# Will this change to a Trainium2 kernel pass its check?

The kernel runs 4 model parts in a row (aimv2, gmlpb, mamba370, rnnt) on the 8 cores of one Trainium2 chip. It is written with Tile and Bass and kept as a source tree under src/, which a build step joins into one file. The check builds it, runs it in the instruction-level simulator with the race detector on, and compares the outputs with a reference. The source before the change passes.

## The change

~~~diff
--- a/src/aimv2/attention.py
+++ b/src/aimv2/attention.py
@@ -102,7 +102,7 @@
         columns = vectors.turn(k, k.bank[1:3])
         lane, c = turned[2]
         lane.hold(nc.tensor, c)
-        warm(k, k.bank[3], 9)
+        warm(k, k.bank[3], 7)
         finished(k, "goff", *added[2:])
         finished(k, ["wsum", "wdiag", "prow"], (k.pe, counts[3]))
         finished(k, "wposT", *turned[2:])
--- a/src/aimv2/dense.py
+++ b/src/aimv2/dense.py
@@ -51,7 +51,7 @@
         counts = [first_sums(k, 0, bank, cols=cols, late=(gate_up.GROUPS[-1][0], ready[-1])) for bank, cols in pieces]
         sums = gate_up.later(k, 0, (k.bank[1], k.bank[2]))
         ready = dense_in.norm_in(k, [(lambda i=i, p=p: first_out(k, 0, *p, counts[i]), p[1]) for i, p in enumerate(pieces)], k.bank[4])
-        k.stream.issue("wout1")
+        k.stream.issue("down11")
         nc.scalar.preload_act_table_set(GELU)
         left = gate_up.later_out(k, 0, (k.bank[1], k.bank[2]), sums)
         k.io[0].hold(nc.tensor, rows)
--- a/src/aimv2/down.py
+++ b/src/aimv2/down.py
@@ -15,13 +15,10 @@
 def first_sums(k, *args, **kwargs):
     Feed(first_pieces(k, *args, **kwargs)).drain()
     return k.pe.n
-def first_part(k, bank):
-    finished(k, ["x1_0", "x1p"], (k.dve, k.dve(k.nc.vector.tensor_tensor(k["x1p"][:], bank[0:ABC, :], k["x1_0"][:, 512:1024], ALU.add))))
 def first_out(k, n, bank, cols=slice(0, 512), count=None):
     k.pe.hold(k.nc.vector, count)
     place = slice(512 * n + cols.start, 512 * n + cols.stop)
-    x = k["x1p"][:, cols] if n else k["x1_0"][:, place]
-    c = k.dve(k.nc.vector.tensor_tensor(k["y0_0"][:, place], bank[0:ABC, cols], x, ALU.add))
+    c = k.dve(k.nc.vector.tensor_tensor(k["y0_0"][:, place], bank[0:ABC, cols], k["x1_0"][:, place], ALU.add))
     finished(k, "y0_0", (k.dve, c))
     return c
 def rest_sums(k, bank, lo, hi):
--- a/src/aimv2/plan.py
+++ b/src/aimv2/plan.py
@@ -39,7 +39,6 @@
     "hid": (W + 32768, [128, 22, OWN], BF16),
     "sg0": (W + 39808, [128, 3, OWN], BF16),
     "sg1": (W + 40768, [128, 3, OWN], BF16),
-    "x1p": (W + 39808, [ABC, 512], F32),
     "dth": (W + 15488, [128, 5, D], BF16),
     "dpart": (W + 39808, [128, 5, D], F32),
     "xo_0": (W + 59136, [ABC, DIM], BF16),
--- a/src/common/outputs.py
+++ b/src/common/outputs.py
@@ -24,16 +24,15 @@
             k.nc.sync.dma_start(out=to, in_=fro)
 def gather_early(k, after):
     with k.tc.issue_after(after.ins):
-        return gather(k, ("y1_all", 768, 512, _tokens(k["y1"], ABC)))
-def store_early(k, y1):
+        return gather(k, ("y1_all", 768, 512, _tokens(k["y1"], ABC)), ("y0_all", 768, 1024, _tokens(k["y0_0"], ABC)))
+def store_early(k, y1, y0):
     mark = k.nc.dram_tensor("mark", [1, 16], BF16)
-    with k.tc.issue_after(k.nc.sync.dma_start(out=mark[:, :], in_=k["recv5_1"][0:1, 0, 0, 0:16]).ins):
+    with k.tc.issue_after(k.nc.sync.dma_start(out=mark[:, :], in_=k["recv5_1"][0:1, 0, 0:16]).ins):
         store(k, k.outs[1], y1[:])
+        store(k, k.outs[0][0:768, :], y0[:])
 def late(k, after):
     with k.tc.issue_after(after.ins):
-        y0, y2, rest, y3 = gather(k, ("y0_all", 768, 1024, _tokens(k["y0_0"], ABC)), ("y2_all", 512, 1024, _tokens(k["y2"], AB)),
-                                  ("y0_rest", 512, 1024, _last(k["y0_1"])), ("y3_all", 480, 512, _halves(k["y3"])))
-    store(k, k.outs[0][0:768, :], y0[:])
+        y2, rest, y3 = gather(k, ("y2_all", 512, 1024, _tokens(k["y2"], AB)), ("y0_rest", 512, 1024, _last(k["y0_1"])), ("y3_all", 480, 512, _halves(k["y3"])))
     store(k, k.outs[2], y2[:])
     store(k, k.outs[0][768:1280, :], rest[:])
     store(k, k.outs[3], y3[:], by=None)
--- a/src/common/vectors.py
+++ b/src/common/vectors.py
@@ -2,13 +2,13 @@
 from src.common.arena import CONST, RECV
 from src.common.dims import BF16, F32, SEQ
 from src.common.pe import flip, flip_out
-FIRST = {"gmlpb_g_a0": 0, "gmlpb_b_a0": 4, "mamba370_g_a": 8, "mamba370_g_o": 16, "taps": 18, "rnnt_g_m": 34, "rnnt_b_m": 38, "rnnt_b_mup": 42,
-         "rnnt_b_in": 58, "rnnt_b_o": 70, "aimv2_g_m": 74}
-ROWS = 82
+FIRST = {"gmlpb_g_a0": 0, "gmlpb_b_a0": 4, "mamba370_g_a": 8, "mamba370_g_o": 16, "taps": 32, "rnnt_g_m": 48, "rnnt_b_m": 52, "rnnt_b_mup": 56,
+         "rnnt_b_in": 72, "rnnt_b_o": 84, "aimv2_g_m": 88, "own_g_o": 96}
+ROWS = 98
 DT_BIAS, A_LOG, SKIP, B_S = slice(0, 4), slice(4, 8), slice(8, 10), slice(10, 202)
 PLAN = {
     "rows": (CONST + 3488, [ROWS, 128], BF16),
-    "cols": (CONST + 1280, [128, ROWS], F32),
+    "cols": (CONST + 768, [128, ROWS], F32),
     "urows": (CONST + 4032, [14, 128], BF16),
     "ucols": (CONST + 4384, [128, 14], F32),
     "brows": (RECV + 10240, [65, 202], BF16),
@@ -30,7 +30,9 @@
     for row, cols in ((0, slice(0, 128)), (32, slice(0, 64)), (64, slice(64, 128))):
         k.pool(nc.gpsimd.memset(k["blhs"][row:row + 1, cols], 1.0))
     for name, lo in FIRST.items():
-        if name != "taps":
+        if name == "own_g_o":
+            lane.dma(start(out=rows[lo:lo + 2, :], in_=ins["mamba370_g_o"][bass.ds(pid * 256, 256)].rearrange("(k p) -> k p", p=128)))
+        elif name != "taps":
             src = ins[name].rearrange("(k p) -> k p", p=128)
             lane.dma(start(out=rows[lo:lo + src.shape[0], :], in_=src))
     taps, lo = ins["mamba370_taps"], FIRST["taps"]
--- a/src/gmlpb/dense_out.py
+++ b/src/gmlpb/dense_out.py
@@ -1,5 +1,5 @@
 from src.aimv2 import gate_up
-from src.aimv2.down import first_part, first_pieces, release, rest_out, rest_sums
+from src.aimv2.down import first_out, release, rest_out, rest_sums
 from src.common.dims import ABC, ALU, LN_EXP
 from src.common.pe import Feed, warm
 from src.common.section import behind, finished, section
@@ -20,6 +20,9 @@
                 for i in range(2):
                     half = slice(64 * i, 64 * i + 64)
                     dve.hold(nc.tensor, dve(nc.vector.tensor_tensor(prod[half, tiles], k["recv3_1"][half].rearrange("p (j i) t -> p i j t", i=2)[:, i], u[half, tiles], ALU.mult)))
+            if g == 0:
+                dve.hold(nc.sync)
+                k.stream.issue("down12")
             for t in range(4 * g, 4 * g + 4):
                 mm = nc.tensor.matmul(k.bank[5][0:ABC, :], prod[:, t, :], k[f"wout{t // 6}"][:, t % 6, :], start=False, stop=t == 11)
         c = pe(mm)
@@ -30,19 +33,17 @@
         pe.hold(nc.vector, c)
         added = dve(nc.vector.tensor_tensor(y[:], k.bank[5][0:ABC, :], k["y0_0"][:, 0:512], ALU.add))
         finished(k, "y1", (dve, added))
-        first = Feed(first_pieces(k, 1, k.bank[7], 0, 16))
-        first.take(8)
+        k.first.take(8)
         sent = norm_in(k, added, k.bank[6])
         finished(k, "send4", (dve, sent))
         dve.hold(nc.tensor, multiplied)
         copied = turned(k, added, k.bank[1])
         finished(k, "y1T", (k.act, copied))
-        first.drain()
+        k.first.drain()
         summed = pe.n
         rest = Feed(rest_sums(k, k.bank[0], 0, 8))
         rest.drain()
-        pe.hold(nc.vector, summed)
-        first_part(k, k.bank[7])
+        first_out(k, 1, k.bank[7], count=summed)
         summed = pe.n
         release(k, 0)
         last = warm(k, k.bank[4], 1, 64)
--- a/src/gmlpb/plan.py
+++ b/src/gmlpb/plan.py
@@ -8,7 +8,7 @@
     "y1": (W + 15552, [ABC, DIM], BF16),
     "wposT": (W + 20480, [128, CORES, T], BF16),
     "goff": (W + 41728, [128, 2, T], F32),
-    "wsum": (CONST + 1632, [ABC, CORES], F32),
+    "wsum": (CONST + 4448, [ABC, CORES], F32),
     "wdiag": (W + 51200, [ABC + 1, CORES, ABC], BF16),
     "brow": (W + 47872, [128, HALF], BF16),
     "gxn": (W + 50976, [ABC, DIM], BF16),
--- a/src/gmlpb/spatial.py
+++ b/src/gmlpb/spatial.py
@@ -1,5 +1,7 @@
 from src.aimv2 import gate_up
+from src.aimv2.down import first_pieces
 from src.common.dims import ALU
+from src.common.pe import Feed
 from src.common.section import behind, finished, section
 from src.gmlpb.config import parts
 from src.mamba370.weights import tap_diagonals
@@ -17,7 +19,7 @@
                     if not started:
                         started = True
                         pe.hold(nc.sync, pe(mm))
-                        k.stream.issue("down10")
+                        k.stream.issue("wout1")
                 pe.hold(nc.vector, pe(mm))
                 out, off = (t.rearrange("p (c t) -> p c t", c=4) for t in (ps[:, 0:384], k["goff"][:, q, 384 * th:384 * th + 384]))
                 copied.append((k.dve, k.dve(nc.vector.scalar_tensor_tensor(k[f"send3_{q}"][:, 4 * th:4 * th + 4, :], out, k["ucols"][:, 12 + q:13 + q], off, ALU.mult, ALU.add))))
@@ -30,7 +32,8 @@
         tap_diagonals(k)
         k.dve.hold(nc.tensor, copied[1][1])
         sums = gate_up.later(k, 2, k.bank[0:2])
-        pe.hold(nc.sync, sums[0])
-        k.stream.issue("down11")
         gate_up.later_tanh(k, 2, k.bank[0], sums[0])
+        k.first = Feed(first_pieces(k, 1, k.bank[7]))
+        k.first.take(4)
+        finished(k, "bank7", (pe, sums[1]))
 
--- a/src/main.py
+++ b/src/main.py
@@ -18,8 +18,6 @@
         "mamba370_dt_bias": (EIGHT,),
         "mamba370_a_log": (EIGHT,),
         "mamba370_skip": (EIGHT,),
-        "mamba370_g_o": (EIGHT,),
-        "mamba370_w_o": (EIGHT, None),
         "rnnt_h0": (EIGHT, None),
     }
 def tile_stack_aimv2_gmlpb_mamba370_rnnt_kernel(tc, ins, outs):
--- a/src/mamba370/loads.py
+++ b/src/mamba370/loads.py
@@ -6,8 +6,10 @@
 def _pg(k):
     return [((ALL, ALL, slice(0, 256)), k.ins["mamba370_w_u"][:, 2048:2304].rearrange("(k p) n -> p k n", p=128)),
             ((ALL, ALL, slice(256, 260)), k.ins["mamba370_w_dt"].rearrange("(k p) n -> p k n", p=128))]
-def _out(k):
-    return [(ALL, k.ins["mamba370_w_o"].rearrange("(f p) n -> p f n", p=128))]
+def _out(h):
+    return lambda k: [(ALL, k.ins["mamba370_w_o"][1024 * h:1024 * h + 1024, 0:512].rearrange("(k p) n -> p k n", p=128))]
+def _own(k):
+    return [(ALL, k.ins["mamba370_w_o"][bass.ds(k.core * 256, 256), 512:1024].rearrange("(f p) n -> p f n", p=128))]
 W_IN = [("wzv", [128, 2, 8, 256], _zv), ("wpg", [128, 8, 260], _pg), ("wf", [128, 4, 772], None)]
-W_OUT = [("mwo", [128, 2, 1024], _out)]
+W_OUT = [*[(f"mwo{h}", [128, 8, 512], _out(h)) for h in range(2)], ("mwos", [128, 2, 512], _own)]
 
--- a/src/mamba370/mix.py
+++ b/src/mamba370/mix.py
@@ -45,9 +45,9 @@
         s.mark(f"R{h}", k.pe, last)
     def finish(self, f):
         k, s = self.k, self.s
-        gated = k[f"gated{f}"][:].rearrange("p c l -> p (c l)")
+        send = k[f"send5_{f}"][:].rearrange("p c l -> p (c l)")
         s.need(k.nc.vector, f"R{2 * f}", f"R{2 * f + 1}", f"Uz{f}")
-        for out, mix, gate in zip(cores(gated), time(self.acc[f][:]), cores(k["zs"][:, f, :])):
+        for out, mix, gate in zip(cores(send), time(self.acc[f][:]), cores(k["zs"][:, f, :])):
             last = k.nc.vector.tensor_tensor(out, mix, gate, ALU.mult)
         s.mark(f"F{f}", k.dve, last)
 
--- a/src/mamba370/own.py
+++ b/src/mamba370/own.py
@@ -1,7 +1,8 @@
-from src.common.dims import AB, ALU, BF16, CORES
+from src.common.dims import AB, ACT, ALU, BF16, CORES
 from src.common.pe import flip, flip_out, mm
 from src.common.norms import rstd
 from src.common.section import finished
+from src.common.vectors import column
 from src.mamba370.config import INNER
 def norm_in(k, ready, bank):
     nc, dve, act, y, st = k.nc, k.dve, k.act, k["y1"], k["mstats"]
@@ -17,14 +18,37 @@
     view, c = flip(k, bank, k["y1"][0:AB, :], AB, 4)
     k.pe.hold(k.nc.scalar, c)
     return k.act(k.nc.scalar.copy(k["y1T"][:], view))
-def scale(k, bank):
+def gains(k, tiles, engine, lane):
+    for t in tiles:
+        w, g = k[f"mwo{t // 8}"][:, t % 8], column(k, "mamba370_g_o", 16)[:, t:t + 1]
+        last = engine.activation(w, w, ACT.Copy, scale=g) if engine is k.nc.scalar else engine.tensor_scalar(w, w, g, None, ALU.mult)
+    return lane, lane(last)
+def squares(k):
+    nc, (m0, m1) = k.nc, (k[f"recv5_{f}"] for f in range(2))
+    first = k.act(nc.scalar.activation(k["sq"][:, 0], m0[:], ACT.Square))
+    return first, k.dve(nc.vector.tensor_tensor(k["sq"][:, 1], m1[:], m1[:], ALU.mult))
+def scale(k, squared, bank):
+    for f, lane in enumerate((k.act, k.dve)):
+        lane.hold(k.nc.tensor, squared[f])
+        for c in range(CORES):
+            last = mm(k, bank[:, 0:AB], k["ones"][:], k["sq"][:, f, c, :], f == c == 0, f == 1 and c == CORES - 1)
+    return rstd(k, k["mrs"][:], bank[:, 0:AB], [(k.pe, k.pe(last))], 1 / INNER)
+def w_out(k, bank):
+    out = _tiles(bank)
+    for f in range(2):
+        for c in range(CORES):
+            for t in range(4):
+                tile = 2 * c + f
+                last = mm(k, out[:, t], k[f"mwo{tile // 8}"][:, tile % 8, 128 * t:128 * t + 128], k[f"recv5_{f}"][:, c, :], f == c == t == 0, f == 1 and c == 7)
+        if f:
+            k.pe(last)
+        yield
+    for h in range(2):
+        k.stream.release(f"mwo{h}", k.pe, k.pe.n)
+def add_up(k, piece, bank):
+    out = _tiles(bank)[:, 2 * piece:2 * piece + 2]
     for c in range(CORES):
-        last = mm(k, bank[:, 0:AB], k["ones"][:], k["recv5_1"][:, c, 2, :], c == 0, c == CORES - 1)
-    return rstd(k, k["mrs"][:], bank[:, 0:AB], [(k.pe, k.pe(last))], 1 / INNER)
-def add_up(k, piece, bank):
-    out = _tiles(bank)[:, 2 * (piece % 2):2 * (piece % 2) + 2]
-    for c in range(CORES):
-        last = mm(k, out, k["ident"][:], k[f"recv5_{piece}"][:, c, 0:2, :], piece % 2 == c == 0, c == CORES - 1)
+        last = mm(k, out, k["ident"][:], k[f"recvb_{piece}"][:, c, :, :], piece == c == 0, c == CORES - 1)
     return k.pe(last)
 def _tiles(bank):
     return bank[:, 0:4 * AB].rearrange("p (t a) -> p t a", t=4)
--- a/src/mamba370/partial.py
+++ b/src/mamba370/partial.py
@@ -1,35 +1,26 @@
-from src.common.dims import ACT, ALU
+from src.common.dims import ALU
 from src.common.vectors import column
-PIECES = ((0, 1), (2, 3), (4, 5), (6, 7))
-BANKS = ((1, "Uz1"), (2, "Uz0"), (5, "X2"), (7, "vd"), (3, "F0"), (6, "X3"), (4, "F1"), (1, "O0"))
+BANKS = ((3, "F0"), (6, "X3"), (4, "F1"), (1, "Uz1"))
 class Partial:
     def __init__(self, k, s):
         self.k, self.s = k, s
     def gain(self):
         k, nc = self.k, self.k.nc
-        k.stream.ready(nc.vector, "mwo")
+        k.stream.ready(nc.vector, "mwos")
         for f in range(2):
-            last = nc.vector.tensor_scalar(k["mwo"][:, f], k["mwo"][:, f], column(k, "mamba370_g_o", 2)[:, f:f + 1], None, ALU.mult)
+            last = nc.vector.tensor_scalar(k["mwos"][:, f], k["mwos"][:, f], column(k, "own_g_o", 2)[:, f:f + 1], None, ALU.mult)
         self.s.mark("wo", k.dve, last)
-    def product(self, t, *features):
+    def product(self, t):
         k, s, nc = self.k, self.s, self.k.nc
         number, reader = BANKS[t]
         s.need(nc.tensor, "wo", reader)
-        for f in features:
+        for f in range(2):
             s.need(nc.tensor, f"F{f}")
-            last = nc.tensor.matmul(k.bank[number][:], k["mwo"][:, f, 128 * t:128 * t + 128], k[f"gated{f}"][:].rearrange("p c l -> p (c l)"), start=f == 0, stop=f == 1)
+            last = nc.tensor.matmul(k.bank[number][:], k["mwos"][:, f, 128 * t:128 * t + 128], k[f"send5_{f}"][:].rearrange("p c l -> p (c l)"), start=f == 0, stop=f == 1)
         s.mark(f"Y{t}", k.pe, last)
     def out(self, t, engine, lane):
         k, s = self.k, self.s
         s.need(engine, f"Y{t}")
         copy = engine.copy if engine is k.nc.scalar else engine.tensor_copy
-        s.mark(f"O{t}", lane, copy(k[f"send5_{t // 2}"][:, :, t % 2, :], k.bank[BANKS[t][0]][:].rearrange("p (c l) -> p c l", c=8)))
-    def square(self, f):
-        k, s = self.k, self.s
-        s.need(k.nc.scalar, f"F{f}", "L3")
-        s.mark(f"Q{f}", k.act, k.nc.scalar.activation(k[f"msq{f}"][:], k[f"gated{f}"][:], ACT.Square))
-    def squares(self):
-        k, s = self.k, self.s
-        s.need(k.nc.vector, "Q0", "Q1")
-        s.mark("Q", k.dve, k.nc.vector.tensor_tensor(k["send5_1"][:, :, 2, :], k["msq0"][:], k["msq1"][:], ALU.add))
+        s.mark(f"O{t}", lane, copy(k[f"sendb_{t // 2}"][:, :, t % 2, :], k.bank[BANKS[t][0]][:].rearrange("p (c l) -> p c l", c=8)))
 
--- a/src/mamba370/plan.py
+++ b/src/mamba370/plan.py
@@ -32,18 +32,15 @@
     "th1": (W + 1024, [128, T], BF16),
     "th2": (W + 2048, [128, T], BF16),
     "th3": (W + 3072, [128, T], BF16),
-    "gated0": (EXTRA + 6144, [128, CORES, AB], BF16),
-    "gated1": (EXTRA + 7168, [128, CORES, AB], BF16),
-    "msq0": (W + 30720, [128, CORES, AB], BF16),
-    "msq1": (W + 31744, [128, CORES, AB], BF16),
-    "send5_0": (W + 24576, [128, CORES, 2, AB], BF16),
-    "send5_1": (W + 26624, [128, CORES, 3, AB], BF16),
-    "send5_2": (W, [128, CORES, 2, AB], BF16),
-    "send5_3": (W + 2048, [128, CORES, 2, AB], BF16),
-    "recv5_0": (RECV, [128, CORES, 2, AB], BF16),
-    "recv5_1": (RECV + 2048, [128, CORES, 3, AB], BF16),
-    "recv5_2": (RECV + 5120, [128, CORES, 2, AB], BF16),
-    "recv5_3": (RECV + 12800, [128, CORES, 2, AB], BF16),
+    "send5_0": (EXTRA + 6144, [128, CORES, AB], BF16),
+    "send5_1": (EXTRA + 7168, [128, CORES, AB], BF16),
+    "recv5_0": (RECV + 12800, [128, CORES, AB], BF16),
+    "recv5_1": (RECV + 13824, [128, CORES, AB], BF16),
+    "sendb_0": (W, [128, CORES, 2, AB], BF16),
+    "sendb_1": (W + 2048, [128, CORES, 2, AB], BF16),
+    "recvb_0": (RECV, [128, CORES, 2, AB], BF16),
+    "recvb_1": (RECV + 2048, [128, CORES, 2, AB], BF16),
+    "sq": (W + 26624, [128, 2, CORES, AB], BF16),
     "y2": (W + 22528, [AB, DIM], BF16),
     "y1T": (W + 19712, [128, 4, AB], BF16),
     "mrs": (W + 6144, [128, AB], F32),
--- a/src/mamba370/sequence.py
+++ b/src/mamba370/sequence.py
@@ -1,10 +1,9 @@
-from src.aimv2.down import first_out, first_pieces
 from src.common.lanes import Steps
-from src.common.pe import Feed, warm
+from src.common.pe import warm
 from src.common.section import behind, finished, section
-from src.mamba370 import link, steps
+from src.mamba370 import link, own, steps
 from src.mamba370.mix import Mix
-from src.mamba370.partial import PIECES, Partial
+from src.mamba370.partial import Partial
 from src.mamba370.project import Project, in_order
 from src.rnnt.loads import biases
 EXP = "exp_and_others"
@@ -16,7 +15,7 @@
         p, mix, part = Project(k, s), Mix(k, s, bank[5:7]), Partial(k, s)
         in_order(k, s)
         s.need(nc.sync, "in4")
-        k.stream.issue("rup0")
+        k.stream.issue("rin1")
         rows = biases(k, k.io[0])
         p.dense("3", bank[1])
         steps.sizes(k, s, bank[7])
@@ -35,7 +34,6 @@
         p.evac("1", *act)
         p.conv("2", bank[3])
         steps.rows_out(k, s, bank[7])
-        part.gain()
         p.conv("3", bank[4])
         p.tanh("2")
         mix.spread(0)
@@ -83,39 +81,27 @@
         mix.join(2)
         mix.far(3)
         mix.product(2)
-        tail = Feed(first_pieces(k, 1, bank[0], 16))
-        s.need(nc.tensor, "behind")
-        tail.take(3)
         p.silu("z0")
         mix.finish(0)
-        part.square(0)
-        for t in range(4):
-            part.product(t, 0)
         mix.join(3)
         mix.product(3)
         mix.finish(1)
-        tail.drain()
-        summed = k.pe.n
-        part.square(1)
+        part.gain()
+        gained = [own.gains(k, tiles, *engine) for tiles, engine in ((range(0, 5), dve), (range(10, 14), act))]
         for t in range(4):
-            part.product(t, 1)
-        part.out(0, *dve)
-        part.out(1, *act)
-        part.squares()
-        part.out(2, *dve)
-        part.out(3, *act)
-        for t in range(4, 8):
-            part.product(t, 0, 1)
+            part.product(t)
             part.out(t, *(act if t % 2 else dve))
-        first_out(k, 1, bank[0], count=summed)
+        gained += [own.gains(k, tiles, *engine) for tiles, engine in ((range(5, 10), dve), (range(14, 16), act))]
+        for h in range(2):
+            finished(k, f"mwo{h}", *gained)
         finished(k, "pre", s.at["C0"])
         finished(k, "u", s.at["K1"])
         finished(k, [f"th{n}" for n in range(4)], s.at["Uz0"])
         finished(k, "bmd", (k.io[0], rows))
-        for i, tiles in enumerate(PIECES):
-            finished(k, f"send5_{i}", *[s.at[f"O{t}"] for t in tiles], *([s.at["Q"]] if i == 1 else []))
-        k.stream.release("mwo", *s.at["Y7"])
+        for f in range(2):
+            finished(k, f"send5_{f}", s.at[f"F{f}"])
+            finished(k, f"sendb_{f}", s.at[f"O{2 * f}"], s.at[f"O{2 * f + 1}"])
+        k.stream.release("mwos", *s.at["Y3"])
         behind(k)
-        s.need(nc.tensor, "O3")
         warm(k, k.bank[7], 1)
 
--- a/src/rnnt/last.py
+++ b/src/rnnt/last.py
@@ -4,7 +4,7 @@
 from src.common.section import behind, finished, section
 from src.mamba370 import own
 from src.rnnt import drive, loop, mlp
-LOADS = {2: "rdn0", 5: "rdn1"}
+LOADS = {0: "rup0", 2: "rup1", 4: "rdn0", 6: "rdn1"}
 def last(k):
     nc = k.nc
     with section(k, "last"):
@@ -13,14 +13,14 @@
         state = loop.first(k, k.bank[5])
         drive.biases(k, state)
         first_n = loop.early(k, state)
-        k.pe.hold(nc.sync, first_n)
-        k.stream.issue("rup1")
         padded = k.pool(nc.gpsimd.memset(k["trC"][:], 0.0))
-        own.add_up(k, 0, k.bank[2])
-        scale = own.scale(k, k.bank[3])
-        summed = own.add_up(k, 1, k.bank[2])
+        squared = own.squares(k)
+        product = Feed(own.w_out(k, k.bank[2]))
+        product.take()
+        scale = own.scale(k, squared, k.bank[3])
+        product.drain()
         nc.scalar.preload_act_table_set(SIGMOID)
-        ready = own.add(k, scale, k.bank[2], summed, "y2T0")
+        ready = own.add(k, scale, k.bank[2], k.pe.n, "y2T0")
         driven = drive.drive(k, ready)
         k.pool.hold(nc.vector, padded)
         at, rest = {}, Feed(rest_sums(k, k.bank[0], 8, 22))
@@ -31,7 +31,7 @@
             if i in (0, 4):
                 at["rows"] = own.rows(k, at.get("second", ready), k.bank[2], f"y2T{i // 4}")
             if i in (1, 2):
-                at["sums"] = own.add_up(k, i + 1, k.bank[3])
+                at["sums"] = own.add_up(k, i - 1, k.bank[3])
             if i:
                 rest.take(1)
             if i == 7:
--- a/src/schedule.py
+++ b/src/schedule.py
@@ -11,16 +11,17 @@
 from src.rnnt.last import last
 from src.rnnt import loads as rnnt_loads
 LOADS = [*gmlpb_loads.POSITION, *aimv2_loads.FIRST, mamba_loads.W_IN[0], gmlpb_loads.W_OUT[0], *mamba_loads.W_IN[1:], *aimv2_loads.DOWN[0],
-         *gmlpb_loads.W_IN, gmlpb_loads.W_OUT[1], *aimv2_loads.DOWN[1][:2], *mamba_loads.W_OUT, aimv2_loads.DOWN[1][2], *rnnt_loads.GATES[2:],
+         *gmlpb_loads.W_IN, *aimv2_loads.DOWN[1][:2], gmlpb_loads.W_OUT[1], aimv2_loads.DOWN[1][2], *mamba_loads.W_OUT, *rnnt_loads.GATES[2:],
          *rnnt_loads.GATES[:2], *rnnt_loads.DENSE]
 SLOT = [*range(14), 1,
         0, 14, 2, 3,
         4, 5, 6,
         7, 0, 2,
-        8, 9, 10,
-        13, 11,
-        2, 12, 7, 14,
-        1, 8, 0, 3, 9]
+        8, 9,
+        10, 11,
+        13, 12, 0,
+        2, 7, 1, 14,
+        10, 3, 4, 8, 0]
 def run(k):
     attention(k)
     turn = "R e S t -> S e R t"
@@ -34,11 +35,10 @@
     arrived = k.nc.gpsimd.tensor_copy(k["ghalf"][0:1, 0:1], k["recv4"][0:1, 0, 0, 0:1])
     early = outputs.gather_early(k, arrived)
     sequence(k)
-    part = lambda i: (k[f"recv5_{i}"][:], k[f"send5_{i}"][:], "R p S q l -> S p R q l")
-    exchange.send(k, part(0), part(1))
-    arrived = k.nc.gpsimd.tensor_copy(k["ghalf"][0:1, 1:2], k["recv5_1"][0:1, 0, 0, 0:1])
+    exchange.send(k, *[(k[f"recv5_{f}"][:], k[f"send5_{f}"][:], "R p S l -> S p R l") for f in range(2)])
+    arrived = k.nc.gpsimd.tensor_copy(k["ghalf"][0:1, 1:2], k["recv5_1"][0:1, 0, 0:1])
     with k.tc.issue_after(arrived.ins):
-        exchange.send(k, part(2), part(3))
+        exchange.send(k, *[(k[f"recvb_{i}"][:], k[f"sendb_{i}"][:], "R p S q l -> S p R q l") for i in range(2)])
     outputs.store_early(k, *early)
     last(k)
     outputs.late(k, arrived)
~~~

## Review

Which load takes which slot before the change?

~~~text
$ cat -n src/schedule.py | sed -n '1,70p'
1	from src.aimv2 import loads as aimv2_loads
2	from src.aimv2.attention import attention
3	from src.aimv2.dense import dense
4	from src.common import exchange, outputs
5	from src.common.dims import ABC
6	from src.gmlpb import loads as gmlpb_loads
7	from src.gmlpb.dense_out import dense_out
8	from src.gmlpb.spatial import spatial
9	from src.mamba370 import loads as mamba_loads
10	from src.mamba370.sequence import sequence
11	from src.rnnt.last import last
12	from src.rnnt import loads as rnnt_loads
13	LOADS = [*gmlpb_loads.POSITION, *aimv2_loads.FIRST, mamba_loads.W_IN[0], gmlpb_loads.W_OUT[0], *mamba_loads.W_IN[1:], *aimv2_loads.DOWN[0],
14	         *gmlpb_loads.W_IN, gmlpb_loads.W_OUT[1], *aimv2_loads.DOWN[1][:2], *mamba_loads.W_OUT, aimv2_loads.DOWN[1][2], *rnnt_loads.GATES[2:],
15	         *rnnt_loads.GATES[:2], *rnnt_loads.DENSE]
16	SLOT = [*range(14), 1,
17	        0, 14, 2, 3,
18	        4, 5, 6,
19	        7, 0, 2,
20	        8, 9, 10,
21	        13, 11,
22	        2, 12, 7, 14,
23	        1, 8, 0, 3, 9]
24	def run(k):
25	    attention(k)
26	    turn = "R e S t -> S e R t"
27	    exchange.send(k, (k["recv1a"][:], k["send1a"][:], turn), (k["recv1b"][:], k["send1b"][:], turn))
28	    dense(k)
29	    exchange.send(k, (k["recv2"][0:ABC], k["gvn"][:].rearrange("p (s f) -> p s f", s=8), "R t S f -> S t R f"))
30	    spatial(k)
31	    exchange.send(k, *[(k[f"recv3_{q}"][:], k[f"send3_{q}"][:], "R f S t -> S f R t") for q in range(2)])
32	    dense_out(k)
33	    exchange.send(k, (k["recv4"][:], k["send4"][:], "R p q l -> S p R q l"))
34	    arrived = k.nc.gpsimd.tensor_copy(k["ghalf"][0:1, 0:1], k["recv4"][0:1, 0, 0, 0:1])
35	    early = outputs.gather_early(k, arrived)
36	    sequence(k)
37	    part = lambda i: (k[f"recv5_{i}"][:], k[f"send5_{i}"][:], "R p S q l -> S p R q l")
38	    exchange.send(k, part(0), part(1))
39	    arrived = k.nc.gpsimd.tensor_copy(k["ghalf"][0:1, 1:2], k["recv5_1"][0:1, 0, 0, 0:1])
40	    with k.tc.issue_after(arrived.ins):
41	        exchange.send(k, part(2), part(3))
42	    outputs.store_early(k, *early)
43	    last(k)
44	    outputs.late(k, arrived)
~~~

src/schedule.py lines 13 to 23 pair LOADS with SLOT. What do issue, ready and release in src/common/stream.py wait on and count?

~~~text
$ cat -n src/common/stream.py | sed -n '1,44p'
1	from src.common.arena import RING, SLOT, SLOTS
2	from src.common.lanes import Lane
3	from src.common.section import finished
4	class Stream:
5	    def __init__(self, k, loads, slots):
6	        self.k, self.loads, self.next = k, loads, 0
7	        self.lane = [Lane(k.tc, f"slot{s}") for s in range(SLOTS + 1)]
8	        self.slot = {load[0]: s for load, s in zip(loads, slots, strict=True)}
9	        self.holder, self.freed = {}, set()
10	        self.credit, self.arrival = {}, {}
11	        k.lanes += self.lane
12	        k.loose |= set(self.lane)
13	    def restart(self):
14	        self.credit, self.arrival = {}, {}
15	    def take(self, engine):
16	        name, shape, _ = self.loads[self.next]
17	        s = self.slot[name]
18	        old = self.holder.get(s)
19	        assert old is None or old in self.freed, f"{name} would overwrite {old}, which is still in use"
20	        for lane, count in self.credit.pop(s, ()):
21	            lane.hold(engine, count)
22	        self.holder[s] = name
23	        self.next += 1
24	        return self.k.place(name, RING + SLOT * s, shape)
25	    def issue(self, upto):
26	        k = self.k
27	        while upto not in self.holder.values() or self.holder[self.slot[upto]] != upto:
28	            name, _, parts = self.loads[self.next]
29	            t, lane = self.take(k.nc.sync), self.lane[self.slot[name]]
30	            for where, src in parts(k):
31	                lane.dma(k.nc.sync.dma_start(out=t[where], in_=src))
32	            self.arrival[name] = lane.n
33	            finished(k, name, (lane, lane.n))
34	    def ready(self, engine, *names):
35	        for name in names:
36	            if name in self.arrival:
37	                self.lane[self.slot[name]].hold(engine, self.arrival[name])
38	    def release(self, name, lane, count, last=True):
39	        s = self.slot[name]
40	        arrived = [(self.lane[s], self.arrival[name])] if name in self.arrival else []
41	        finished(self.k, name, *arrived, (lane, count))
42	        if last:
43	            self.credit[s] = ((lane, count),)
44	            self.freed.add(name)
~~~

src/common/stream.py shows that take asserts the old holder is freed, that issue runs forward until the named load, and that release keeps one credit per slot. What do finished, behind and section order in src/common/section.py?

~~~text
$ cat -n src/common/section.py | sed -n '1,31p'
1	from contextlib import contextmanager
2	@contextmanager
3	def section(k, name):
4	    for lane in k.lanes:
5	        lane.restart()
6	    k.stream.restart()
7	    k.used, k.early, done = {}, {}, {}
8	    with k.tc.tile_critical(name=name, done=done):
9	        yield
10	        ends = [(lane, lane.n) for lane in k.lanes if lane.n and lane not in k.loose]
11	        for tensor_name, tensor in k.used.items():
12	            for lane, count in k.early.get(tensor_name, ends):
13	                done.setdefault((lane.sem, count), []).append(tensor[:])
14	        for lane in k.lanes:
15	            if lane.n:
16	                done.setdefault((lane.sem, lane.n), [])
17	    k.used = None
18	def finished(k, names, *at):
19	    last = {}
20	    for lane, count in at:
21	        last[lane] = max(count, last.get(lane, 0))
22	    at = tuple(last.items())
23	    for n in [names] if isinstance(names, str) else names:
24	        k.early[n] = at
25	def behind(k):
26	    t = k["scrap"]
27	    k.dve(k.nc.vector.memset(t[0:1, 0:1], 0.0))
28	    k.act(k.nc.scalar.copy(t[32:33, 0:1], k["eps"][32:33, :]))
29	    if k.pool.n:
30	        k.pool.hold(k.nc.gpsimd)
31	        k.pool(k.nc.gpsimd.memset(t[64:65, 0:1], 0.0))
~~~

src/common/section.py line 24 makes the last finished call for a name the one that counts. This look at src/mamba370/plan.py asks which Mamba tiles lie near W + 24576 to W + 31744 and how recv5 and send5 are placed.

~~~text
$ cat -n src/mamba370/plan.py | sed -n '1,53p'
1	from src.common.arena import CONST, EXTRA, RECV
2	from src.common.arena import WORK as W
3	from src.common.dims import AB, BF16, CORES, F32
4	from src.mamba370.config import DIM, T
5	PLAN = {
6	    "dtap": (W + 41856, [128, 16, 128], BF16),
7	    "dskip": (W + 45952, [128, 2, 128], BF16),
8	    "hn": (W + 16896, [AB, 512], BF16),
9	    "mjunk": (W + 17920, [AB, 512], BF16),
10	    "send4": (W + 18944, [128, 4, AB], BF16),
11	    "mstats": (W + 64896, [128, 8], F32),
12	    "recv4": (RECV + 8704, [128, CORES, 4, AB], BF16),
13	    "mhT": (W + 20448, [128, 4, T], BF16),
14	    "pre": (W + 24544, [128, 4, 516], BF16),
15	    "u": (W + 28672, [128, 4, T], BF16),
16	    "zs": (W + 9728, [128, 2, T], BF16),
17	    **{n: (CONST + 2688 + 64 * i, [128, 4, 4], F32) for i, n in enumerate(("xb", "ab", "da", "runp"))},
18	    "parts": (CONST + 3744, [128, 4, 12], BF16),
19	    "runt": (CONST + 3840, [128, 4, 4], F32),
20	    "run3": (W + 47872, [12, T], BF16),
21	    "runc": (W + 51968, [128, 4, 4], F32),
22	    "dtc": (W + 52032, [128, 4, 4], F32),
23	    "vd": (W + 52096, [128, 4, 4, 64], BF16),
24	    "gt": (W + 54144, [128, 1280], BF16),
25	    "fd0": (W + 56704, [128, 1280], BF16),
26	    "fd1": (W + 16896, [128, 1280], BF16),
27	    "lt0": (W + 59264, [128, 1280], BF16),
28	    "lt1": (W + 61824, [128, 1280], BF16),
29	    "dg0": (W + 6144, [128, 4, 128], F32),
30	    "dg1": (W + 49920, [128, 4, 128], F32),
31	    "th0": (W, [128, T], BF16),
32	    "th1": (W + 1024, [128, T], BF16),
33	    "th2": (W + 2048, [128, T], BF16),
34	    "th3": (W + 3072, [128, T], BF16),
35	    "gated0": (EXTRA + 6144, [128, CORES, AB], BF16),
36	    "gated1": (EXTRA + 7168, [128, CORES, AB], BF16),
37	    "msq0": (W + 30720, [128, CORES, AB], BF16),
38	    "msq1": (W + 31744, [128, CORES, AB], BF16),
39	    "send5_0": (W + 24576, [128, CORES, 2, AB], BF16),
40	    "send5_1": (W + 26624, [128, CORES, 3, AB], BF16),
41	    "send5_2": (W, [128, CORES, 2, AB], BF16),
42	    "send5_3": (W + 2048, [128, CORES, 2, AB], BF16),
43	    "recv5_0": (RECV, [128, CORES, 2, AB], BF16),
44	    "recv5_1": (RECV + 2048, [128, CORES, 3, AB], BF16),
45	    "recv5_2": (RECV + 5120, [128, CORES, 2, AB], BF16),
46	    "recv5_3": (RECV + 12800, [128, CORES, 2, AB], BF16),
47	    "y2": (W + 22528, [AB, DIM], BF16),
48	    "y1T": (W + 19712, [128, 4, AB], BF16),
49	    "mrs": (W + 6144, [128, AB], F32),
50	    "mpart": (W + 6400, [128, 4, AB], F32),
51	    "y2T0": (W + 7424, [128, 4, AB], BF16),
52	    "y2T1": (W + 8192, [128, 4, AB], BF16),
53	}
~~~

This look at src/mamba370/sequence.py asks what the old section does in order.

~~~text
$ cat -n src/mamba370/sequence.py | sed -n '8,87p'
8	from src.mamba370.project import Project, in_order
9	from src.rnnt.loads import biases
10	EXP = "exp_and_others"
11	def sequence(k):
12	    nc, bank = k.nc, k.bank
13	    act, dve = (nc.scalar, k.act), (nc.vector, k.dve)
14	    with section(k, "mamba_sequence"):
15	        s = Steps(k)
16	        p, mix, part = Project(k, s), Mix(k, s, bank[5:7]), Partial(k, s)
17	        in_order(k, s)
18	        s.need(nc.sync, "in4")
19	        k.stream.issue("rup0")
20	        rows = biases(k, k.io[0])
21	        p.dense("3", bank[1])
22	        steps.sizes(k, s, bank[7])
23	        p.evac("3", *dve)
24	        p.dense("2", bank[2])
25	        steps.logs(k, s, bank[7])
26	        nc.scalar.preload_act_table_set(EXP)
27	        p.dense("0", bank[0])
28	        p.evac("2", *dve)
29	        steps.softplus(k, s)
30	        steps.run(k, s, bank[7])
31	        p.dense("1", bank[1], "E3")
32	        p.evac("0", *act)
33	        steps.parts(k, s, bank[7])
34	        steps.rows(k, s, bank[7])
35	        p.evac("1", *act)
36	        p.conv("2", bank[3])
37	        steps.rows_out(k, s, bank[7])
38	        part.gain()
39	        p.conv("3", bank[4])
40	        p.tanh("2")
41	        mix.spread(0)
42	        p.silu("2")
43	        mix.spread(1)
44	        p.tanh("3")
45	        mix.cut(0)
46	        p.conv("1", bank[3], "U2")
47	        p.silu("3")
48	        mix.near(0)
49	        mix.cut(1)
50	        p.conv("0", bank[4], "U3")
51	        p.tanh("1")
52	        mix.near(1)
53	        link.links(k, s, [bank[2], bank[0], bank[7]])
54	        p.silu("1")
55	        p.tanh("0")
56	        p.dense("z1", bank[1], "E1")
57	        link.diagonal(k, s)
58	        mix.far(0)
59	        p.silu("0")
60	        link.behind(k, s)
61	        mix.acc = bank[3:5]
62	        mix.spread(2)
63	        mix.skip(0, "U1")
64	        link.turn_values(k, s, bank[7], "behind")
65	        mix.far(1)
66	        mix.cut(2)
67	        mix.join(0)
68	        mix.spread(3)
69	        mix.skip(1, "U0")
70	        p.dense("z0", bank[2], "behind")
71	        k.stream.release("wf", k.pe, k.pe.n)
72	        p.tanh("z1")
73	        link.values(k, s, bank[7])
74	        mix.near(2)
75	        mix.product(0)
76	        mix.cut(3)
77	        mix.join(1)
78	        mix.far(2)
79	        mix.product(1)
80	        p.silu("z1")
81	        p.tanh("z0")
82	        mix.near(3)
83	        mix.join(2)
84	        mix.far(3)
85	        mix.product(2)
86	        tail = Feed(first_pieces(k, 1, bank[0], 16))
87	        s.need(nc.tensor, "behind")
~~~

This look at src/aimv2/loads.py asks for the names and shapes of FIRST and DOWN, in the order in which LOADS takes them.

~~~text
$ cat -n src/aimv2/loads.py | sed -n '1,28p'
1	import concourse.bass as bass
2	from src.common.dims import A, AB, ABC, B, C, D
3	ALL = slice(None)
4	def _cols(name, lo, n, k0=0, k1=1024):
5	    return lambda k: [(ALL, k.ins[name][k0:k1, lo:lo + n].rearrange("(k p) n -> p k n", p=128))]
6	def _two(lo, n):
7	    return lambda k: [((ALL, i), k.ins[f"aimv2_w_{m}"][:, lo:lo + n].rearrange("(k p) n -> p k n", p=128)) for i, m in enumerate(("gate", "up"))]
8	def _down(n, j, cnt):
9	    return lambda k: [((ALL, slice(0, cnt)), k.ins["aimv2_w_down"][1024 * j:1024 * j + 128 * cnt, 512 * n:512 * n + 512].rearrange("(k p) n -> p k n", p=128))]
10	FIRST = [(f"wo{j}", [128, 4, 1024], _cols("aimv2_w_o", 0, 1024, 512 * j, 512 * j + 512)) for j in range(2)]
11	for _j in range(5):
12	    FIRST += [(f"{m}{_j}", [128, 8, 512], _cols(f"aimv2_w_{m}", 512 * _j, 512)) for m in ("gate", "up")]
13	FIRST += [("gu5", [128, 2, 8, 256], _two(2560, 256))]
14	DOWN = [[(f"down{n}{j}", [128, 8, 512], _down(n, j, cnt)) for j, cnt in enumerate((8, 8, 6))] for n in range(2)]
15	def x_tile(k, i):
16	    k.io[i].dma(k.nc.sync.dma_start(out=k[f"xt{i}"][:], in_=k.ins["aimv2_x"][128 * i:128 * i + 128, :]))
17	def gain(k, lane):
18	    lane.dma(k.nc.sync.dma_start(out=k["garows"][:], in_=k.ins["aimv2_g_a"].rearrange("(p k) -> p k", k=8)))
19	def qkv_weight(k, n, lane):
20	    lane.dma(k.nc.sync.dma_start(out=k["wqkv"][:, "qkv".index(n)], in_=k.ins[f"aimv2_w_{n}"].rearrange("(p k) n -> p k n", k=8)))
21	def own_rows(k, lane, pid):
22	    nc, x, abc, d = k.nc, k.ins["aimv2_x"], k["xo_0"], k["xo_1"]
23	    lane.dma(nc.gpsimd.dma_start(out=abc[0:A, :], in_=x[0:480, :].rearrange("(i r) f -> i r f", i=10)[:, bass.ds(pid * 6, 6), :]))
24	    for out, lo, hi, n in ((abc[A:AB, :], 480, 512, B), (abc[AB:ABC, :], 512, 768, C)):
25	        lane.dma(nc.gpsimd.dma_start(out=out, in_=x[lo:hi, :][bass.ds(pid * n, n), :]))
26	    for n in range(2):
27	        lane.dma(nc.gpsimd.dma_start(out=d[D * n:D * n + D, :], in_=x[768:1280, 512 * n:512 * n + 512][bass.ds(pid * D, D), :]))
28	    return lane.n
~~~

src/aimv2/loads.py gives FIRST 13 entries, so gate3 takes slot 10, up3 slot 11, gate4 slot 12 and up4 slot 13. When does src/aimv2/gate_up.py release each?

~~~text
$ cat -n src/aimv2/gate_up.py | sed -n '1,73p'
1	from src.common.dims import ABC, ACT, ALU, D, OWN
2	from src.common.lanes import Ring
3	AHEAD = [(0, 3), (3, 3)]
4	WHOLE = [(6, 2)]
5	PART = [(8, 5), (13, 5), (18, 4)]
6	GROUPS = AHEAD + WHOLE + PART
7	LATER = [(8, 4), (12, 5), (17, 5)]
8	FIRST, LAST, ALL = (0, ABC), (ABC, D), (0, OWN)
9	def _weight(k, which, f):
10	    if f < 20:
11	        name = f"{('gate', 'up')[which]}{f // 4}"
12	        return name, k[name][:, :, 128 * (f % 4):128 * (f % 4) + 128]
13	    return "gu5", k["gu5"][:, which, :, 128 * (f - 20):128 * (f - 20) + 128]
14	def _sums(k, pair, tiles, tokens, width, free=True):
15	    (f0, cnt), (t0, n) = tiles, tokens
16	    for f in range(f0, f0 + cnt):
17	        counts = []
18	        for which in range(2):
19	            name, w = _weight(k, which, f)
20	            k.stream.ready(k.nc.tensor, name)
21	            at = width * (f - f0) + (t0 if width == OWN else 0)
22	            for kt in range(8):
23	                last = k.nc.tensor.matmul(pair[which][:, at:at + n], w[:, kt, :], k["h2T"][:, kt, t0:t0 + n], start=kt == 0, stop=kt == 7)
24	            if f == f0 + cnt - 1 or f % 4 == 3:
25	                counts.append(k.pe(last))
26	        if free and (f % 4 == 3 or f == 21):
27	            for m in ("gate", "up") if f < 20 else ():
28	                k.stream.release(f"{m}{f // 4}", k.pe, k.pe.n)
29	            if f == 21:
30	                k.stream.release("gu5", k.pe, k.pe.n)
31	    return counts
32	def ahead(k, g, pair):
33	    _sums(k, pair, AHEAD[g], LAST, OWN, False)
34	def later(k, g, pair):
35	    return _sums(k, pair, LATER[g], LAST, D)
36	def _tokens(g, bank):
37	    return bank[:, 0:D * LATER[g][1]].rearrange("p (i t) -> p i t", t=D)
38	def later_tanh(k, g, bank, count):
39	    k.pe.hold(k.nc.scalar, count)
40	    k.dve.hold(k.nc.scalar)
41	    return k.act(k.nc.scalar.activation(k["dth"][:, 0:LATER[g][1]], _tokens(g, bank), ACT.Tanh, scale=0.5))
42	def later_mul(k, g, pair, count=0):
43	    nc, (f0, cnt) = k.nc, LATER[g]
44	    part = k["dpart"][:, 0:cnt]
45	    k.dve(nc.vector.scalar_tensor_tensor(part, k["dth"][:, 0:cnt], 1.0, _tokens(g, pair[0]), ALU.add, ALU.mult))
46	    k.pe.hold(nc.vector, count)
47	    k.dve.hold(nc.vector)
48	    return k.dve(nc.vector.scalar_tensor_tensor(k["hid"][:, f0:f0 + cnt, ABC:OWN], part, 0.5, _tokens(g, pair[1]), ALU.mult, ALU.mult))
49	def later_out(k, g, pair, counts):
50	    k.act.hold(k.nc.vector, later_tanh(k, g, pair[0], counts[0]))
51	    return later_mul(k, g, pair, counts[1])
52	def gate_up(k, ready, behind):
53	    nc, act, dve, hid = k.nc, k.act, k.dve, k["hid"]
54	    banks = Ring([(k.bank[2 * i], k.bank[2 * i + 1]) for i in range(2)])
55	    for lane, c in ready:
56	        lane.hold(nc.tensor, c)
57	    sg_read = {}
58	    for g, (f0, cnt) in enumerate(GROUPS):
59	        pair = banks.take(nc.tensor)
60	        tokens, width = (FIRST, OWN) if g < 2 else (ALL, OWN) if g < 3 else (FIRST, ABC)
61	        read = _sums(k, pair, (f0, cnt), tokens, width, g < 3)
62	        sg = k[f"sg{g % 2}"][:].rearrange("p i t -> p (i t)")[:, 0:width * cnt].rearrange("p (i t) -> p i t", t=width)
63	        view = [p[:, 0:width * cnt].rearrange("p (i t) -> p i t", t=width) for p in pair]
64	        k.pe.hold(nc.scalar, read[0])
65	        if g >= 2:
66	            dve.hold(nc.scalar, sg_read[g - 2])
67	        c = act(nc.scalar.activation(sg, view[0], ACT.Silu))
68	        act.hold(nc.vector, c)
69	        k.pe.hold(nc.vector, read[1])
70	        sg_read[g] = dve(nc.vector.tensor_tensor(hid[:, f0:f0 + cnt, 0:width], sg, view[1], ALU.mult))
71	        banks.give((act, c), (dve, sg_read[g]))
72	        behind(g)
73	    return [sg_read[g] for g in range(len(GROUPS))]
~~~

The slots 8 to 13 are freed by later in src/aimv2/gate_up.py before the new issues. The added own.gains has no stream.ready for mwo0 or mwo1. Where else in src/ do loads get issued or awaited?

~~~text
$ grep -rnE 'stream\.(issue|ready|take)' src
src/aimv2/down.py:10:        k.stream.ready(nc.tensor, f"down{n}{f // 8}")
src/aimv2/down.py:31:            k.stream.ready(nc.tensor, f"down{n}{f // 8}")
src/aimv2/project.py:12:            k.stream.ready(nc.tensor, f"wo{h // 4}")
src/aimv2/dense.py:17:        k.stream.issue("wout0")
src/aimv2/dense.py:23:        k.stream.issue("wpg")
src/aimv2/dense.py:32:        k.stream.take(nc.vector)
src/aimv2/dense.py:40:                k.stream.issue(ISSUE[g])
src/aimv2/dense.py:54:        k.stream.issue("wout1")
src/aimv2/attention.py:43:        k.stream.issue("gate4")
src/aimv2/gate_up.py:20:            k.stream.ready(k.nc.tensor, name)
src/gmlpb/dense_in.py:28:        k.stream.ready(nc.tensor, name)
src/gmlpb/dense_in.py:53:            k.stream.ready(nc.tensor, *[name for name, *_ in pieces])
src/gmlpb/dense_out.py:13:        k.stream.ready(nc.tensor, "wout0", "wout1")
src/gmlpb/offset.py:6:    k.stream.ready(nc.scalar, name)
src/gmlpb/position.py:8:        k.stream.ready(g, name)
src/gmlpb/spatial.py:20:                        k.stream.issue("down10")
src/gmlpb/spatial.py:34:        k.stream.issue("down11")
src/mamba370/partial.py:10:        k.stream.ready(nc.vector, "mwo")
src/mamba370/sequence.py:19:        k.stream.issue("rup0")
src/mamba370/weights.py:11:    k.stream.ready(nc.vector, name)
src/rnnt/drive.py:15:    k.stream.ready(nc.tensor, "rin0", "rin1")
src/rnnt/last.py:17:        k.stream.issue("rup1")
src/rnnt/last.py:30:                k.stream.issue(LOADS[i])
src/rnnt/loop.py:26:    k.stream.ready(k.nc.tensor, "rback0", "rback1")
src/rnnt/mlp.py:15:    k.stream.ready(k.nc.tensor, "rwo")
src/rnnt/mlp.py:61:    k.stream.ready(nc.tensor, "rup0", "rup1", "rdn0", "rdn1")
~~~

The complete list of ready lines names mwo alone among the Mamba W_OUT loads. This look at src/mamba370/project.py asks what in_order, in4, tanh and silu make the scalar and vector engines wait for.

~~~text
$ cat -n src/mamba370/project.py | sed -n '1,48p'
1	from src.common.dims import A, AB, ACT, ALU, CORES, STEPS
2	from src.mamba370.config import VAL, Z
3	def cores(t):
4	    t = t.rearrange("p (c l) -> p c l", c=CORES)
5	    return t[:, :, 0:A].rearrange("p c (i j) -> p c i j", i=STEPS), t[:, :, A:AB]
6	def time(t):
7	    return t[:, 0:480].rearrange("p (i c j) -> p c i j", i=STEPS, c=CORES), t[:, 480:512].rearrange("p (c j) -> p c j", c=CORES)
8	def in_order(k, s):
9	    nc, recv, hT = k.nc, k["recv4"], k["mhT"]
10	    for t, (engine, lane) in enumerate(((nc.vector, k.dve), (nc.scalar, k.act), (nc.vector, k.dve), (nc.scalar, k.act))):
11	        copy = engine.copy if engine is nc.scalar else engine.tensor_copy
12	        s.mark(f"in{t}", lane, copy(hT[:, t, 0:480].rearrange("p (i c j) -> p i c j", i=STEPS, c=CORES), recv[:, :, t, 0:A].rearrange("p c (i j) -> p i c j", i=STEPS)))
13	    s.mark("in4", k.dve, nc.vector.tensor_copy(hT[:, :, 480:512].rearrange("p k (c j) -> p k c j", c=CORES), recv[:, :, :, A:AB].rearrange("p c k j -> p k c j")))
14	class Project:
15	    def __init__(self, k, s):
16	        self.k, self.s, self.bank, self.slot = k, s, {}, {}
17	    def dense(self, f, bank, *after):
18	        k, s = self.k, self.s
19	        lo = Z + 128 * int(f[1]) if f[0] == "z" else VAL + 128 * int(f)
20	        s.need(k.nc.tensor, *after)
21	        for kt in range(4):
22	            last = k.nc.tensor.matmul(bank[:].rearrange("p (c l) -> p c l", c=CORES), k["wf"][:, kt, lo:lo + 128], k["recv4"][:, :, kt, :], start=kt == 0, stop=kt == 3)
23	        self.bank[f] = bank
24	        s.mark("P" + f, k.pe, last)
25	    def evac(self, f, engine, lane):
26	        k, s = self.k, self.s
27	        s.need(engine, "P" + f)
28	        copy = engine.copy if engine is k.nc.scalar else engine.tensor_copy
29	        for out, src in zip(time(k["pre"][:, int(f), 4:516]), cores(self.bank[f][:])):
30	            last = copy(out, src)
31	        s.mark("E" + f, lane, last)
32	    def conv(self, f, bank, *after):
33	        k, s, n = self.k, self.s, int(f)
34	        s.need(k.nc.tensor, "E" + f, *after)
35	        for j in range(4):
36	            last = k.nc.tensor.matmul(bank[:], k["dtap"][:, 4 * n + j, :], k["pre"][:, n, 1 + j:513 + j], start=j == 0, stop=j == 3)
37	        self.bank[f] = bank
38	        s.mark("C" + f, k.pe, last)
39	    def tanh(self, f):
40	        k, s, used = self.k, self.s, list(self.slot)
41	        n = self.slot[f] = len(used) % 4
42	        s.need(k.nc.scalar, ("P" if f[0] == "z" else "C") + f, *(["U" + used[-4]] if len(used) > 3 else []))
43	        s.mark("T" + f, k.act, k.nc.scalar.activation(k[f"th{n}"][:], self.bank[f][:], ACT.Tanh))
44	    def silu(self, f):
45	        k, s, n = self.k, self.s, self.slot[f]
46	        out = k["zs"][:, int(f[1]), :] if f[0] == "z" else k["u"][:, int(f), :]
47	        s.need(k.nc.vector, "T" + f)
48	        s.mark("U" + f, k.dve, k.nc.vector.scalar_tensor_tensor(out, k[f"th{n}"][:], 1.0, self.bank[f][:], ALU.add, ALU.mult))
~~~

This look at src/aimv2/plan.py asks where y0_0 and the x tiles lie, since y0_0 columns 512 to 1023 are now written before the Mamba section.

~~~text
$ cat -n src/aimv2/plan.py | sed -n '6,47p'
6	PLAN = {
7	    "hT": (W, [128, 8, T], BF16),
8	    "wqkv": (W + 20480, [128, 3, 8, 128], BF16),
9	    "qT": (W + 26624, [128, T], BF16),
10	    "kT": (W + 29184, [128, T], BF16),
11	    "v": (W + 31744, [128, 10, 132], BF16),
12	    "garows": (W + 34400, [128, 8], BF16),
13	    "ga": (W + 34400 + 256, [128, 8], F32),
14	    "stats1": (W + 34688, [128, 2, 16], F32),
15	    "junk": (W + 34816, [128, DIM], BF16),
16	    "squares": (W + 31744, [128, DIM], BF16),
17	    **{f"xn{i}": (W + 36864 + 2048 * i, [128, DIM], BF16) for i in range(XN)},
18	    **{f"xt{i}": (W + 45056 + 2048 * i, [128, DIM], BF16) for i in range(TILES)},
19	    **{f"pT{i}": (W + 38912 + 1024 * i, [128, 512], BF16) for i in range(PT)},
20	    "diag": (W + 47104, [128, 4, 128], BF16),
21	    "nmb0": (W + 48128, [128, 512], BF16),
22	    "nmb1": (W + 49152, [128, 512], BF16),
23	    "mixn": (W + 50176, [128, 4, 128], BF16),
24	    "send1a": (RECV + 14848, [128, 8, ABC], BF16),
25	    "send1b": (EXTRA + 6144, [128, 8, D], BF16),
26	    "mx": (CONST + 5216, [128, 10, 4], F32),
27	    "nm": (CONST + 5376, [128, 10], F32),
28	    "rinv": (CONST + 5440, [128, 12], F32),
29	    "recv1a": (RECV, [128, 8, ABC], BF16),
30	    "recv1b": (RECV + 1536, [128, 8, D], BF16),
31	    "x1_0": (W, [ABC, DIM], F32),
32	    "x1_1": (W + 4096, [128, 512], F32),
33	    "h2_0": (W + 6144, [ABC, DIM], BF16),
34	    "h2_1": (W + 8192, [128, 512], BF16),
35	    "h2T": (W + 9216, [128, 8, OWN], BF16),
36	    "y0_0": (W + 12352, [ABC, DIM], BF16),
37	    "y0_1": (W + 14400, [128, 512], BF16),
38	    "stats2": (W + 15424, [128, 16], F32),
39	    "hid": (W + 32768, [128, 22, OWN], BF16),
40	    "sg0": (W + 39808, [128, 3, OWN], BF16),
41	    "sg1": (W + 40768, [128, 3, OWN], BF16),
42	    "x1p": (W + 39808, [ABC, 512], F32),
43	    "dth": (W + 15488, [128, 5, D], BF16),
44	    "dpart": (W + 39808, [128, 5, D], F32),
45	    "xo_0": (W + 59136, [ABC, DIM], BF16),
46	    "xo_1": (W + 61184, [128, 512], BF16),
47	}
~~~

y0_0 ends at W + 14400 and zs of the Mamba plan ends at W + 11776, so they do not meet. This look at src/mamba370/mix.py asks which waits the scalar and vector engines take there, and whether any of them covers the arrival of mwo1.

~~~text
$ cat -n src/mamba370/mix.py | sed -n '1,52p'
1	from src.common.dims import ACT, ALU
2	from src.mamba370.config import BEHIND, BLOCKS, HEAD
3	from src.mamba370.project import cores, time
4	class Mix:
5	    def __init__(self, k, s, banks):
6	        self.k, self.s, self.banks, self.acc = k, s, banks, None
7	    def spread(self, h):
8	        k, s = self.k, self.s
9	        s.need(k.nc.tensor, "rows", *([f"X{h - 2}"] if h > 1 else []))
10	        s.mark(f"S{h}", k.pe, k.nc.tensor.matmul(self.banks[h % 2][:], k["heads"][:, h:h + 1].to_broadcast([12, 128]), k["run3"][:], start=True, stop=True))
11	    def cut(self, h):
12	        k, s = self.k, self.s
13	        s.need(k.nc.vector, f"S{h}", "columns", *([f"D{h - 2}"] if h > 1 else []))
14	        bank = self.banks[h % 2][:].rearrange("p (a t) -> p a t", a=4)
15	        s.mark(f"M{h}", k.dve, k.nc.vector.tensor_tensor(k[f"dg{h % 2}"][:], bank, k["runt"][:, :, h].unsqueeze(2).to_broadcast([128, 4, 128]), ALU.min))
16	    def near(self, h):
17	        k, s, rc = self.k, self.s, self.k["runc"]
18	        s.need(k.nc.scalar, f"M{h}", "columns", *([f"J{h - 2}"] if h > 1 else []))
19	        for a in range(4):
20	            last = k.nc.scalar.activation(k[f"fd{h % 2}"][:, 128 * a:128 * a + 128], k[f"dg{h % 2}"][:, a, :], ACT.Exp, bias=rc[:, a, h:h + 1])
21	        s.mark(f"D{h}", k.act, last)
22	    def far(self, h):
23	        k, s, rc = self.k, self.s, self.k["runc"]
24	        s.need(k.nc.scalar, f"M{h}")
25	        for a, (lo, cols) in enumerate(BEHIND):
26	            last = k.nc.scalar.activation(k[f"fd{h % 2}"][:, BLOCKS + lo:BLOCKS + lo + cols], self.banks[h % 2][:, 128 * a + 128:512], ACT.Exp, bias=rc[:, a, h:h + 1])
27	        s.mark(f"X{h}", k.act, last)
28	    def join(self, h):
29	        k, s = self.k, self.s
30	        s.need(k.nc.vector, f"X{h}", "diagonal", "behind", *([f"R{h - 2}"] if h > 1 else []))
31	        s.mark(f"J{h}", k.dve, k.nc.vector.tensor_tensor(k[f"lt{h % 2}"][:], k[f"fd{h % 2}"][:], k["gt"][:], ALU.mult))
32	    def skip(self, f, *after):
33	        k, s = self.k, self.s
34	        s.need(k.nc.tensor, f"U{f}", *after)
35	        s.mark(f"K{f}", k.pe, k.nc.tensor.matmul(self.acc[f][:], k["dskip"][:, f, :], k["u"][:, f, :], start=True, stop=False, skip_group_check=True))
36	    def product(self, h):
37	        k, s, nc, i = self.k, self.s, self.k.nc, h % 2
38	        out = self.acc[h // 2][HEAD * i:HEAD * i + HEAD, :]
39	        s.need(nc.tensor, f"J{h}", "vd")
40	        for a in range(4):
41	            last = nc.tensor.matmul(out[:, 128 * a:128 * a + 128], k["vd"][:, a, h, :], k[f"lt{i}"][:, 128 * a:128 * a + 128], start=False, stop=a == 3, skip_group_check=True)
42	            if a < 3:
43	                lo, cols = BEHIND[a]
44	                last = nc.tensor.matmul(out[:, 128 * a + 128:512], k["vd"][:, a, h, :], k[f"lt{i}"][:, BLOCKS + lo:BLOCKS + lo + cols], start=False, stop=False, skip_group_check=True)
45	        s.mark(f"R{h}", k.pe, last)
46	    def finish(self, f):
47	        k, s = self.k, self.s
48	        gated = k[f"gated{f}"][:].rearrange("p c l -> p (c l)")
49	        s.need(k.nc.vector, f"R{2 * f}", f"R{2 * f + 1}", f"Uz{f}")
50	        for out, mix, gate in zip(cores(gated), time(self.acc[f][:]), cores(k["zs"][:, f, :])):
51	            last = k.nc.vector.tensor_tensor(out, mix, gate, ALU.mult)
52	        s.mark(f"F{f}", k.dve, last)
~~~

This look asks over docs/ whether Tile adds waits between the instructions in the body of a critical section.

~~~text
$ grep -rnE '([Qq]ueue|ring|DMA).*(FIFO|in order|out of order|complete)|tile_critical' docs
(library or docs, not printed)
~~~

The documentation says that Tile adds no waits between the instructions in the body of a critical section. Does the check report the access to mwo0 and mwo1 without a stream.ready?

## Verdict

1. The change splits mamba370_w_o into mwo0 (slot 13), mwo1 (slot 12) and mwos (slot 0). down12 is the last load issued before mamba_sequence, so issue("rin1") on nc.sync starts all three inside that section.
2. Before, src/mamba370/partial.py line 10 waited for mwo on the vector engine ahead of scaling it. Now gain waits for mwos alone. own.gains has no stream.ready, yet the vector engine rewrites mwo0 and part of mwo1 (tiles 0 to 9), and the scalar engine rewrites tiles 10 to 15 of mwo1.
3. Each slot has its own semaphore (stream.py line 7). None of the scalar waits in project.py and mix.py covers mwo1. The vector engine waits for the arrival of mwos, and Tile adds no waits between the instructions of the section's body.
4. Slots: later in gate_up.py releases gate2/up2 and gate3/up3 before down10, down11, wout1 and down12.
5. y0_0 (W + 12352 to W + 14400) misses zs (ends W + 11776). sendb_0 follows F1, hence Uz0.
6. Open: the full occupancy of W + 26624 in the last section, and the uncounted bank 7 matmuls in spatial, likely ordered on PE. The missing arrival wait weighs most: DMA write against engine access is a data race.

Forecast: data race.

## The check

~~~text
tile_stack_aimv2_gmlpb_mamba370_rnnt.py: 52 modules, 2233 lines
E   concourse.bass_interp.WorkerRaceCondition: Worker process crashed during simulation: 1 (exit code 1), 2 (exit code 1), 3 (exit code 1), 4 (exit code 1), 5 (exit code 1), 6 (exit code 1), 7 (exit code 1), 8 (exit code 1)
E   Worker 1 raised bass_rust.RaceCondition: Single-core race (core 0)
E   READ(timed_kernel/mwo1_3578) without proper synchronization with prior op WRITE(timed_kernel/mwo1_3578) that updates slot12 to 32, but this READ only waited on slot12 >= 16. The prior op is SDMA packets on HWDGE queue of SP (qSPDynamicHW) engines 0,1,2,3,4,5,6,7,8,9,10,11,12,13,14,15 (#60 on engine 0).
E   Prior Instruction I-3579 :  SP DMACopy wait:S[DMAHOSTGEN0_88]>=16 out=[dt.bfloat16@timed_kernel/mwo1_3578_set:[[4096, 128], [512, 8], [1, 512]]] in=[dt.bfloat16@mamba370_w_o_set+1048576:[[1024, 128], [131072, 8], [1, 512]]] queue=qSPDynamicHW mode=Copy oob_is_err=True cce_op=AluOpType.bypass single_packet=False ant_dge_precooked=True  update:S[slot12]+=16 layer=timed_kernel
E   Current Instruction I-3897 : ACT Activation out=[dt.bfloat16@timed_kernel/mwo1_3578_set+1024:[[4096, 128], [1, 512]]] in=[dt.bfloat16@timed_kernel/mwo1_3578_set+1024:[[4096, 128], [1, 512]], 0, dt.float32@timed_kernel/cols_1246_set+26:[[98, 128], [1, 1]], 0] func=ActivationFunctionType.Copy  layer=timed_kernel
E   Prior WRITE AP: PhysicalAccessPattern(ap=[[4096, 128], [512, 8], [1, 512]], offset=0, dtype=dt.bfloat16, dynamic_ap_info=None, memref='timed_kernel/mwo1_3578', memsetref='timed_kernel/mwo1_3578_set', shape_register=None, bass_ap=None)
E   Current READ AP: PhysicalAccessPattern(ap=[[4096, 128], [1, 512]], offset=1024, dtype=dt.bfloat16, dynamic_ap_info=None, memref='timed_kernel/mwo1_3578', memsetref='timed_kernel/mwo1_3578_set', shape_register=None, bass_ap=None)
E   Shadow view of prior WRITE:599
E   Shadow view of current READ:2197
E   Prior Instruction Traceback:
E     File "test_sim_stack_aimv2_gmlpb_mamba370_rnnt.py", line 1161, in test_tile_stack_aimv2_gmlpb_mamba370_rnnt
E       _rtest()
E     File "test_sim_stack_aimv2_gmlpb_mamba370_rnnt.py", line 867, in test_tile_stack_aimv2_gmlpb_mamba370_rnnt
E       _ret = tile_stack_aimv2_gmlpb_mamba370_rnnt_kernel(tc, ins, outs)
E     File "src/main.py:26, in tile_stack_aimv2_gmlpb_mamba370_rnnt_kernel
E       schedule__run(k)
E     File "src/schedule.py:37, in schedule__run
E       mamba370_sequence__sequence(k)
E     File "src/mamba370/sequence.py:18, in mamba370_sequence__sequence
E       k.stream.issue("rin1")
E     File "src/common/stream.py:31, in issue
E       lane.dma(k.nc.sync.dma_start(out=t[where], in_=src))
E   Current Instruction Traceback:
E     File "test_sim_stack_aimv2_gmlpb_mamba370_rnnt.py", line 1161, in test_tile_stack_aimv2_gmlpb_mamba370_rnnt
E       _rtest()
E     File "test_sim_stack_aimv2_gmlpb_mamba370_rnnt.py", line 867, in test_tile_stack_aimv2_gmlpb_mamba370_rnnt
E       _ret = tile_stack_aimv2_gmlpb_mamba370_rnnt_kernel(tc, ins, outs)
E     File "src/main.py:26, in tile_stack_aimv2_gmlpb_mamba370_rnnt_kernel
E       schedule__run(k)
E     File "src/schedule.py:37, in schedule__run
E       mamba370_sequence__sequence(k)
E     File "src/mamba370/sequence.py:90, in mamba370_sequence__sequence
E       gained = [mamba370_own__gains(k, tiles, *engine) for tiles, engine in ((range(0, 5), dve), (range(10, 14), act))]
E     File "src/mamba370/own.py:24, in mamba370_own__gains
E       last = engine.activation(w, w, common_dims__ACT.Copy, scale=g) if engine is k.nc.scalar else engine.tensor_scalar(w, w, g, None, common_dims__ALU.mult)
E   caused by RuntimeError: in instruction I-3897: OpDebugInfo(OpDebugInfoData { op_name: None, tensorizer_id: None, filename: Some("tile_stack_aimv2_gmlpb_mamba370_rnnt.py"), lineno: Some(1359), bass_funcname: Some("mamba370_own__gains"), kernel_name: Some("test_tile_stack_aimv2_gmlpb_mamba370_rnnt:timed_kernel"), 
E   (The other workers' errors are in this exception's `raised`, and on stderr.)
1 failed
~~~

## Finding the cause

The result answers that the check does report the race: the scalar engine's access to mwo1 at src/mamba370/own.py line 24 waited only on slot12 >= 16. Does a wait for each weight's arrival in own.gains let the check pass?

The message names an unordered read of mwo1 by an ACT activation (src/mamba370/own.py line 24, called from sequence.py line 90) against the DMA write that raises slot12 to 32; the read had waited for slot12 >= 16 at most. The DMA is started in the same critical section by k.stream.issue("rin1") at sequence.py line 18, and Tile adds no waits between the instructions of that section's body. The change replaced mwo by mwo0, mwo1 and mwos, and Partial.gain waits only for mwos on the vector engine. The added gains function scales tiles of mwo0 and mwo1 on the vector and scalar engines without stream.ready. Nothing therefore orders the DMA of mwo1 before the activation. The vector engine's scaling of mwo0 and mwo1 has no wait for their own arrivals either; it follows gain's wait for mwos.

~~~diff
--- a/src/mamba370/own.py
+++ b/src/mamba370/own.py
@@ -20,6 +20,7 @@
     return k.act(k.nc.scalar.copy(k["y1T"][:], view))
 def gains(k, tiles, engine, lane):
     for t in tiles:
+        k.stream.ready(engine, f"mwo{t // 8}")
         w, g = k[f"mwo{t // 8}"][:, t % 8], column(k, "mamba370_g_o", 16)[:, t:t + 1]
         last = engine.activation(w, w, ACT.Copy, scale=g) if engine is k.nc.scalar else engine.tensor_scalar(w, w, g, None, ALU.mult)
     return lane, lane(last)
~~~

The vector engine waits for slot13 and slot12, the scalar engine for slot12, before scaling. The DMAs depend on nothing that these engines do later, so no deadlock is likely, and the kernel likely passes; the open points on the last section remain possible.

~~~text
tile_stack_aimv2_gmlpb_mamba370_rnnt.py: 52 modules, 2234 lines
Relative error of output 0 in the simulator: 3.589e-03
Relative error of output 1 in the simulator: 5.473e-03
Relative error of output 2 in the simulator: 7.302e-03
Relative error of output 3 in the simulator: 8.531e-03
1 passed
~~~

## Why

In mamba_sequence, k.stream.issue("rin1") starts the DMA that fills mwo1 and raises slot12 to 32. The added gains in src/mamba370/own.py scaled mwo1 on the scalar engine without a wait for that arrival; gain in src/mamba370/partial.py waited for mwos, on the vector engine. The detector raised RaceCondition on the ACT read of mwo1. With k.stream.ready inside gains, on whichever engine scales the tile, the check passed. The printed error names only the scalar engine and mwo1, so the runs do not isolate whether the vector engine's added waits were needed.

Scaling a Mamba output weight whose load starts in the same section held where the scaling engine waited for its arrival, and failed where the scalar engine had no such wait for mwo1.

Read before the verdict: src/schedule.py:1-70, src/common/stream.py:1-44, src/common/section.py:1-31, src/mamba370/plan.py:1-53, src/mamba370/sequence.py:8-87, src/aimv2/loads.py:1-28, src/aimv2/gate_up.py:1-73, src/mamba370/project.py:1-48, src/aimv2/plan.py:6-47, src/mamba370/mix.py:1-52.
